# Will this change to a Trainium2 kernel pass its check?

The kernel runs 3 model parts in a row (pythia1b, helium, granmoe) on the 8 cores of one Trainium2 chip. It is written with Tile and Bass and kept as a source tree under src/, which a build step joins into one file. The check builds it, runs it in the instruction-level simulator with the race detector on, and compares the outputs with a reference. The source before the change passes.

## The change

~~~diff
--- a/src/common/banks.py
+++ b/src/common/banks.py
@@ -8,16 +8,15 @@
 class Banks:
     def __init__(self, nc):
         self.ring = [Bank(nc, i) for i in range(8)]
-        self.turn = 0
     def next(self, section):
-        bank = self.ring[self.turn % len(self.ring)]
-        self.turn += 1
+        bank = self.ring.pop(0)
+        self.ring.append(bank)
         section.banks[bank.tensor.name] = bank
         return bank
     def hold(self, section, n):
         held = [self.next(section) for _ in range(n)]
-        self.ring, self.turn = [bank for bank in self.ring if bank not in held], 0
+        self.ring = [bank for bank in self.ring if bank not in held]
         return held
     def release(self, held):
-        self.ring, self.turn = self.ring + held, 0
+        self.ring = self.ring + held
 
--- a/src/common/matmul.py
+++ b/src/common/matmul.py
@@ -1,3 +1,4 @@
+from src.common.names import P
 from src.common.order import wait
 def group(k, bank, out, pairs, *marks):
     nc = k.nc
@@ -6,4 +7,23 @@
     for i, (left, right) in enumerate(pairs):
         inst = nc.tensor.matmul(out, lhsT=left, rhs=right, start=i == 0, stop=i == last)
     return k.pe.up(inst)
+class Grid:
+    def __init__(self, k, s, count, cols, per=2):
+        self.k, self.count, self.cols, self.per = k, count, cols, per
+        self.banks = k.banks.hold(s, -(-count // per))
+        self.empty = list(self.banks)
+    def bank(self, i):
+        return self.banks[i // self.per]
+    def out(self, i, n=P):
+        at = self.cols * (i % self.per)
+        return self.bank(i).f[0:n, at:at + self.cols]
+    def add(self, i, left, right, last=False):
+        bank, nc = self.bank(i), self.k.nc
+        start = bank in self.empty
+        if start:
+            self.empty.remove(bank)
+            wait(nc.tensor, bank.free)
+        return nc.tensor.matmul(self.out(i, left.shape[-1]), lhsT=left, rhs=right, start=start, stop=last, skip_group_check=True)
+    def close(self):
+        self.k.banks.release(self.banks)
 
--- a/src/pythia1b/down.py
+++ b/src/pythia1b/down.py
@@ -1,21 +1,43 @@
 from src.common import evacuate, matmul
 from src.common.names import P
 from src.pythia1b.config import FF_TILES, HALF, HEAD_TILES
+LAST = 2
+def operands(k, half, d):
+    p = k.py
+    cols = slice(d * P, (d + 1) * P)
+    pairs = [(p.w_o[:, m, cols], p.mix[half][:, m, :]) for m in range(HEAD_TILES)]
+    return pairs + [(p.w_down[f // 2][:, f % 2, cols], p.hid[half][f][:]) for f in range(FF_TILES)]
 def tile(k, s, half, d, engine):
     nc, p = k.nc, k.py
     bank = k.banks.next(s)
-    cols = slice(d * P, (d + 1) * P)
-    pairs = [(p.w_o[:, m, cols], p.mix[half][:, m, :]) for m in range(HEAD_TILES)]
-    pairs += [(p.w_down[f // 2][:, f % 2, cols], p.hid[half][f][:]) for f in range(FF_TILES)]
-    done = matmul.group(k, bank, bank.f[:, 0:HALF], pairs)
+    done = matmul.group(k, bank, bank.f[:, 0:HALF], operands(k, half, d))
     there = evacuate.copy(k, engine or (nc.scalar if d // 2 % 2 else nc.vector), bank, done, p.part[half][d % 2][:, d // 2, :], bank.f[:, 0:HALF])
     s.frees(there, p.part[half][d % 2])
-    k.mark["down"] = there
     return done
+def used(k, s, half, done):
+    p = k.py
+    s.frees(done, p.w_o, *p.w_down, p.mix[half], *p.hid[half])
 def tiles(k, s, half, which, engine=None):
-    p = k.py
     for d in which:
         done = tile(k, s, half, d, engine)
-    s.frees(done, p.w_o, *p.w_down, p.mix[half], *p.hid[half])
+    used(k, s, half, done)
+    return done
+def grid(k, s, half, which):
+    nc, p = k.nc, k.py
+    made = matmul.Grid(k, s, len(which), HALF)
+    pairs = [operands(k, half, d) for d in which]
+    n = len(pairs[0])
+    for c in range(n - LAST):
+        for i, both in enumerate(pairs):
+            made.add(i, *both[c])
+    for i, both in enumerate(pairs):
+        for c in range(n - LAST, n):
+            inst = made.add(i, *both[c], c == n - 1)
+        if i % 2:
+            done, r = k.pe.up(inst), which[i - 1] // 2
+            out, src = p.part[half][which[i] % 2][:, r:r + 2, :], made.bank(i).f[:, 0:2 * HALF].rearrange("p (i t) -> p i t", i=2)
+            s.frees(evacuate.copy(k, nc.scalar if i // 2 % 2 else nc.vector, made.bank(i), done, out, src), p.part[half][which[i] % 2])
+    used(k, s, half, done)
+    made.close()
     return done
 
--- a/src/pythia1b/norm.py
+++ b/src/pythia1b/norm.py
@@ -69,9 +69,10 @@
         s.frees(done, p.split)
         s.frees(marks[-1], out)
     return marks
-def centre(k, bank, done, n, rows, tmp, weight, *marks):
+def centre(k, bank, src, done, rows, tmp, weight, *marks):
     nc, p = k.nc, k.py
+    n = src.shape[-1]
     wait(nc.vector, done, *marks)
-    bank.free = m = k.dve.up(nc.vector.scalar_tensor_tensor(out=tmp[:, 0:n], in0=p.mean[:, rows], scalar=weight, in1=bank.f[:, 0:n], op0=ALU.mult, op1=ALU.add))
+    bank.free = m = k.dve.up(nc.vector.scalar_tensor_tensor(out=tmp[:, 0:n], in0=p.mean[:, rows], scalar=weight, in1=src, op0=ALU.mult, op1=ALU.add))
     return k.dve.up(nc.vector.tensor_tensor(out=tmp[:, 0:n], in0=tmp[:, 0:n], in1=p.root[:, rows], op=ALU.mult), after=m)
 
--- a/src/pythia1b/project.py
+++ b/src/pythia1b/project.py
@@ -28,7 +28,7 @@
     tmp, column = p.tmp[slot % 2], p.folded[:, slot, 1:2]
     wait(nc.vector, done, k.mark.get(("tmp", slot % 2)))
     summed = k.dve.up(nc.vector.tensor_scalar(out=column, in0=bank.f[:, ROWS + 1:ROWS + 2], scalar1=bias, scalar2=scale, op0=ALU.add, op1=ALU.mult))
-    m = norm.centre(k, bank, done, ROWS, ALL, tmp, bank.f[:, ROWS:ROWS + 1], *spread)
+    m = norm.centre(k, bank, bank.f[:, 0:ROWS], done, ALL, tmp, bank.f[:, ROWS:ROWS + 1], *spread)
     wait(nc.scalar, m)
     there = k.act.up(nc.scalar.activation(out=out, in_=tmp[:], func=ACT.Identity, bias=column, scale=scale))
     k.mark["tmp", slot % 2] = there
--- a/src/pythia1b/up.py
+++ b/src/pythia1b/up.py
@@ -2,24 +2,49 @@
 from src.common.names import ACT, ALU, P
 from src.common.order import wait
 from src.pythia1b import norm
-from src.pythia1b.config import HALF, K, LATE, columns
-def product(k, s, half, f):
+from src.pythia1b.config import FF_TILES, HALF, K, LATE, columns
+SIDE_BY_SIDE = 8
+def operands(k, half, f, c):
     p = k.py
-    bank = k.banks.next(s)
     first = columns(half).start
     n = HALF + 2 if half == LATE else HALF
-    pairs = [(p.w_up[c // 4][:, c % 4, f * P:(f + 1) * P], p.hm[:, c, first:first + n]) for c in range(K)]
-    done = matmul.group(k, bank, bank.f[:, 0:n], pairs)
-    s.frees(done, p.hm, *p.w_up)
-    return bank, done
-def finish(k, s, half, f, bank, done):
+    return p.w_up[c // 4][:, c % 4, f * P:(f + 1) * P], p.hm[:, c, first:first + n]
+class Late:
+    def __init__(self, k, s):
+        self.k, self.s, self.done = k, s, 0
+        self.grid = matmul.Grid(k, s, FF_TILES, HALF + 2)
+    def steps(self, n):
+        for c in range(self.done, self.done + n):
+            for f in range(FF_TILES):
+                self.grid.add(f, *operands(self.k, LATE, f, c))
+        self.done += n
+    def finish(self):
+        k, s, grid = self.k, self.s, self.grid
+        assert self.done == SIDE_BY_SIDE
+        for both in zip(range(0, FF_TILES, 2), range(1, FF_TILES, 2)):
+            for f in both:
+                for c in range(SIDE_BY_SIDE, K):
+                    inst = grid.add(f, *operands(k, LATE, f, c), c == K - 1)
+            done = k.pe.up(inst)
+            for f in both:
+                finish(k, s, LATE, f, grid.bank(f), grid.out(f), done)
+        s.frees(done, k.py.hm, *k.py.w_up)
+        grid.close()
+def product(k, s, half, f):
+    bank = k.banks.next(s)
+    pairs = [operands(k, half, f, c) for c in range(K)]
+    out = bank.f[:, 0:HALF]
+    done = matmul.group(k, bank, out, pairs)
+    s.frees(done, k.py.hm, *k.py.w_up)
+    return bank, out, done
+def finish(k, s, half, f, bank, src, done):
     nc, p = k.nc, k.py
     pre, kept, m = p.pre[f % 4], p.folded[:, 6 + f, :], None
     if half == LATE:
         wait(nc.vector, done)
-        m = k.dve.up(nc.vector.tensor_tensor(out=kept, in0=bank.f[:, HALF:HALF + 2], in1=p.up_bias[:, f, :], op=ALU.add))
+        m = k.dve.up(nc.vector.tensor_tensor(out=kept, in0=src[:, HALF:HALF + 2], in1=p.up_bias[:, f, :], op=ALU.add))
         s.frees(m, p.up_bias)
-    m = norm.centre(k, bank, done, HALF, columns(half), pre, kept[:, 0:1], m, k.mark.get(("pre", f % 4)))
+    m = norm.centre(k, bank, src[:, 0:HALF], done, columns(half), pre, kept[:, 0:1], m, k.mark.get(("pre", f % 4)))
     wait(nc.scalar, m)
     there = k.act.up(nc.scalar.activation(out=p.hid[half][f][:], in_=pre[:], func=ACT.Gelu_apprx_tanh, bias=kept[:, 1:2], scale=1.0))
     k.mark["hid", half, f] = k.mark["pre", f % 4] = there
--- a/src/schedule.py
+++ b/src/schedule.py
@@ -53,26 +53,28 @@
     with Section(k) as s:
         k.stream.run(s, helium_load.gate_up(k, 0))
         rest = scores.emit(k, s)
-        up.tiles(k, s, LATE, (0,))
+        k.nc.scalar.preload_act_table(ACT.Gelu_apprx_tanh)
+        late = up.Late(k, s)
+        late.steps(2)
         project.turn_values(k, s)
         for one in rest:
             scores.divide(k, s, *one)
-        up.tiles(k, s, LATE, (1, 2))
+        late.steps(2)
         mix.turn(k, s, LATE)
-        up.tiles(k, s, LATE, (3,))
+        late.steps(2)
         mix.values(k, s, LATE)
-        up.tiles(k, s, LATE, (4,))
+        late.steps(1)
         mix.turn(k, s, EARLY)
-        up.tiles(k, s, LATE, (5,))
+        late.steps(1)
         mix.values(k, s, EARLY)
-        up.tiles(k, s, LATE, (6, 7))
+        late.finish()
         s.frees(k.mark["scores"], p.q, p.k)
     with Section(k) as s:
         tables.residual(k, s)
         rotation.spread(k, s)
     rotation.emit(k)
     with Section(k) as s:
-        down.tiles(k, s, LATE, EVEN)
+        down.grid(k, s, LATE, EVEN)
     k.x.scatter_parts(p.recv[LATE][0][:], p.part[LATE][0][:])
     values = granmoe_load.cache(k, "v")
     with Section(k) as s:
@@ -96,9 +98,9 @@
 def helium(k):
     nc, p = k.nc, k.py
     with Section(k) as s:
-        bank, done = up.product(k, s, EARLY, 7)
+        *product, done = up.product(k, s, EARLY, 7)
         gains = helium_norm.gains(k, s, 0)
-        up.finish(k, s, EARLY, 7, bank, done)
+        up.finish(k, s, EARLY, 7, *product, done)
         odd_weights(k, s, gains[0], done)
         nc.scalar.preload_act_table(ACT.Sqrt)
         wait(nc.scalar, done)
~~~

## Review

The change replaces the bank ring's turn counter, adds a Grid of shared PSUM banks in matmul.py, and reorders the work in up.py, down.py and schedule.py. First the old schedule.py: what runs between and around the LATE up tiles?

~~~text
$ cat -n src/schedule.py | sed -n '1,80p'
1	from src.common import rows, setup, warm
2	from src.common.exchange import Exchange
3	from src.common.kernel import Kernel
4	from src.common.names import ACT, ENG
5	from src.common.order import Section, wait
6	from src.granmoe import keys, load as granmoe_load, mix as granmoe_mix, norm as granmoe_norm, output, project as granmoe_project
7	from src.granmoe import rotation, scores as granmoe_scores
8	from src.granmoe.plan import Plan as GranmoePlan
9	from src.helium import down as helium_down, fold as helium_fold, gate, load as helium_load, norm as helium_norm
10	from src.helium.config import LAST
11	from src.helium.plan import Plan as HeliumPlan
12	from src.pythia1b import down, fold, load, mix, norm, project, scores, tables, up
13	from src.pythia1b.config import EARLY, LATE
14	from src.pythia1b.plan import Plan as PythiaPlan
15	EVEN, ODD = range(0, 16, 2), range(1, 16, 2)
16	def run(tc, ins, outs):
17	    k = Kernel(tc, ins, outs)
18	    setup.place(k)
19	    k.py, k.he, k.gr = PythiaPlan(k), HeliumPlan(k), GranmoePlan(k)
20	    targets = [*k.py.recv[LATE], *k.py.recv[EARLY], *k.py.y, k.gr.y1, *k.he.recv, k.gr.recv, *k.py.first_rows, *k.he.rows, k.py.rows[EARLY]]
21	    with tc.manual_schedule():
22	        setup.early(k)
23	        first_loads(k)
24	        k.x = Exchange(k, [t[:] for t in targets] + [k.py.late_rows[:, :, :, :]], 17)
25	        first_rows(k)
26	        attention_and_late_rows(k)
27	        late_exchange(k)
28	        helium(k)
29	        granmoe(k)
30	        ends(k)
31	        k.x.close()
32	    k.arena.close()
33	def first_loads(k):
34	    with Section(k) as s:
35	        load.rows(k, s)
36	        k.nc.scalar.preload_act_table(ACT.Sqrt)
37	        k.stream.batch(s, k.small[5], load.angles(k) + granmoe_load.angles(k), k.nc.scalar)
38	        k.stream.batch(s, k.small[0], k.vectors[0].loads(), k.nc.sync)
39	        k.stream.batch(s, k.small[1], k.vectors[1].loads(), k.nc.sync)
40	        wait(k.nc.gpsimd, k.mark["x", 2])
41	        s.frees(k.pool.up(k.nc.gpsimd.memset(k.py.seen[:], 0.0)), k.py.seen)
42	def first_rows(k):
43	    load.own_columns(k)
44	    with Section(k) as s:
45	        for name, marks in zip(("w_k", "w_q", "w_v"), (k.stream.run(s, w) for w in load.projections(k))):
46	            for i, mark in enumerate(marks):
47	                k.mark[name, i] = mark
48	        k.stream.run(s, load.weights(k))
49	        vectors, more = norm.emit(k, s)
50	        project.emit(k, s, vectors, more)
51	def attention_and_late_rows(k):
52	    p = k.py
53	    with Section(k) as s:
54	        k.stream.run(s, helium_load.gate_up(k, 0))
55	        rest = scores.emit(k, s)
56	        up.tiles(k, s, LATE, (0,))
57	        project.turn_values(k, s)
58	        for one in rest:
59	            scores.divide(k, s, *one)
60	        up.tiles(k, s, LATE, (1, 2))
61	        mix.turn(k, s, LATE)
62	        up.tiles(k, s, LATE, (3,))
63	        mix.values(k, s, LATE)
64	        up.tiles(k, s, LATE, (4,))
65	        mix.turn(k, s, EARLY)
66	        up.tiles(k, s, LATE, (5,))
67	        mix.values(k, s, EARLY)
68	        up.tiles(k, s, LATE, (6, 7))
69	        s.frees(k.mark["scores"], p.q, p.k)
70	    with Section(k) as s:
71	        tables.residual(k, s)
72	        rotation.spread(k, s)
73	    rotation.emit(k)
74	    with Section(k) as s:
75	        down.tiles(k, s, LATE, EVEN)
76	    k.x.scatter_parts(p.recv[LATE][0][:], p.part[LATE][0][:])
77	    values = granmoe_load.cache(k, "v")
78	    with Section(k) as s:
79	        wait(k.nc.sync, down.tiles(k, s, LATE, ODD[:4]))
80	        k.stream.run(s, values[:2])
~~~

The lines showed the old order: LATE tile 0 after scores.emit, tiles 1 to 5 between project.turn_values, mix.turn and mix.values, and tiles 6 and 7 after the last mix.values. Next order.py: how do Section, wait, frees and the counters record who frees a bank or a tile?

~~~text
$ cat -n src/common/order.py | sed -n '1,80p'
1	class Count:
2	    def __init__(self, tc, name):
3	        self.name, self.sem = name, tc.alloc_semaphore(name)
4	        self.n = 0
5	        self.entry = 0
6	        self.seen = {}
7	    def up(self, inst, after=None, by=1):
8	        if after is not None and after[1] > after[0].entry:
9	            inst.wait_op(after[0].sem, after[1] - after[0].entry, "sem-ge")
10	        inst.then_inc(self.sem, by)
11	        self.n += by
12	        return self, self.n
13	def flat(marks):
14	    for mark in marks:
15	        if isinstance(mark, list):
16	            yield from flat(mark)
17	        elif mark is not None:
18	            yield mark
19	def wait(engine, *marks):
20	    for mark in flat(marks):
21	        count, value = mark
22	        if value > count.entry and value > count.seen.get(engine, 0):
23	            engine.wait_ge(count.sem, value - count.entry)
24	            count.seen[engine] = value
25	class Section:
26	    def __init__(self, k):
27	        self.k, self.done, self.last, self.constants = k, {}, {}, {}
28	    def __enter__(self):
29	        for count in self.k.counts:
30	            count.entry = count.n
31	            count.seen = {}
32	        self.guard = self.k.tc.tile_critical(done=self.done)
33	        self.guard.__enter__()
34	        self.banks = {}
35	        self.k.section = self
36	        return self
37	    def frees(self, mark, *tensors):
38	        count, value = mark
39	        assert value > count.entry, "a mark from before this section"
40	        for t in tensors:
41	            before = self.last.get((t.name, count.name))
42	            self.last[t.name, count.name] = (count, max(value, before[1] if before else 0), t)
43	    def __exit__(self, *exc):
44	        if exc[0] is None:
45	            for bank in self.banks.values():
46	                for mark in flat([bank.free]):
47	                    if mark[1] > mark[0].entry:
48	                        self.frees(mark, bank.tensor)
49	            for count, value, t in self.last.values():
50	                self.done.setdefault((count.sem, value - count.entry), []).append(t[:])
51	            for count in self.k.counts:
52	                if count.n > count.entry:
53	                    self.done.setdefault((count.sem, count.n - count.entry), [])
54	            if self.done:
55	                self.done[next(iter(self.done))].extend(t[:] for t in self.constants.values())
56	            self.k.section = None
57	        return self.guard.__exit__(*exc)
~~~

order.py lines 19 to 24 and 45 to 53 show that a wait skips marks from before the section and that banks enter the section's done list by their last free mark. Which are the takers of banks in src/pythia1b, and what are the sizes HALF and K?

~~~text
$ grep -rnE 'banks\.|"down"|norm\.centre|FF_TILES|HALF =|HALF,|K =|ROWS =' src/pythia1b
src/pythia1b/down.py:3:from src.pythia1b.config import FF_TILES, HALF, HEAD_TILES
src/pythia1b/down.py:6:    bank = k.banks.next(s)
src/pythia1b/down.py:9:    pairs += [(p.w_down[f // 2][:, f % 2, cols], p.hid[half][f][:]) for f in range(FF_TILES)]
src/pythia1b/down.py:13:    k.mark["down"] = there
src/pythia1b/mix.py:3:from src.pythia1b.config import HALF, HEAD_TILES, LATE, Q, key_tiles
src/pythia1b/mix.py:6:    bank = k.banks.next(s)
src/pythia1b/mix.py:25:        bank = k.banks.next(s)
src/pythia1b/norm.py:20:    bank = k.banks.next(s)
src/pythia1b/norm.py:61:        bank = k.banks.next(s)
src/pythia1b/config.py:1:ROWS, K = 384, 16
src/pythia1b/config.py:2:HALF = 192
src/pythia1b/config.py:6:HEAD_TILES, FF_TILES = 2, 8
src/pythia1b/config.py:10:    return slice(half * HALF, half * HALF + HALF)
src/pythia1b/tables.py:6:    bank = k.banks.next(s)
src/pythia1b/tables.py:23:        bank = k.banks.next(s)
src/pythia1b/project.py:18:    banks = [k.banks.next(s) for _ in tiles]
src/pythia1b/project.py:31:    m = norm.centre(k, bank, done, ROWS, ALL, tmp, bank.f[:, ROWS:ROWS + 1], *spread)
src/pythia1b/project.py:41:    bank = k.banks.next(s)
src/pythia1b/plan.py:2:from src.pythia1b.config import FF_TILES, HALF, K, Q, ROWS
src/pythia1b/plan.py:27:        self.up_bias = a("const", 1760, "up_bias", [P, FF_TILES, 2], F32, (2, 6))
src/pythia1b/plan.py:44:        self.hid = [[a("hid", 3072 * (1 - h) + 384 * f, f"hid{h}{f}", [P, HALF], BF, (4, 5) if h else (6, 10)) for f in range(FF_TILES)] for h in range(2)]
src/pythia1b/fold.py:4:from src.pythia1b.config import HALF, columns
src/pythia1b/fold.py:18:    bank = k.banks.next(s)
src/pythia1b/up.py:5:from src.pythia1b.config import HALF, K, LATE, columns
src/pythia1b/up.py:8:    bank = k.banks.next(s)
src/pythia1b/up.py:22:    m = norm.centre(k, bank, done, HALF, columns(half), pre, kept[:, 0:1], m, k.mark.get(("pre", f % 4)))
src/pythia1b/scores.py:7:    bank = k.banks.next(s)
src/pythia1b/rotary.py:6:    bank = k.banks.next(s)
~~~

config.py gives HALF 192 and K 16, so two outputs of HALF + 2 columns end at 388 in a bank. Hazards named: a bank taken again before its reader is issued once four are held; the accumulate flag of the second output in a bank; the Gelu table order. In scores.py, what stays in a bank across issue order?

~~~text
$ cat -n src/pythia1b/scores.py | sed -n '1,70p'
1	from src.common import softmax
2	from src.common.order import wait
3	from src.pythia1b.config import HEAD_TILES, Q
4	def tile(k, s, i):
5	    nc, p = k.nc, k.py
6	    keys = 192 if i < 2 else 384
7	    bank = k.banks.next(s)
8	    out = bank.f[0:Q, 0:keys]
9	    wait(nc.tensor, bank.free)
10	    for m in range(HEAD_TILES):
11	        nc.tensor.matmul(out, lhsT=p.q[:, m, i * Q:(i + 1) * Q], rhs=p.k[:, m, 0:keys], start=m == 0, stop=False, skip_group_check=True)
12	    done = k.pe.up(nc.tensor.matmul(bank.f[0:Q, i * Q:keys], lhsT=k.use(k.ident)[0:Q, 0:Q], rhs=k.mask[:, 0:keys - i * Q], start=False, stop=True, skip_group_check=True))
13	    return bank, done, out, p.p[i][:, 0:keys], p.soft[:, i, :]
14	def powers(k, made):
15	    bank, done, out, p, soft = made
16	    return softmax.powers(k, bank, done, out, p, soft), p, soft
17	def divide(k, s, i, *powers_):
18	    k.mark["p", i] = there = softmax.divide(k, *powers_)
19	    s.frees(there, k.py.p[i], k.py.soft)
20	def emit(k, s):
21	    made = {i: tile(k, s, i) for i in (2, 3, 0, 1)}
22	    k.mark["scores"] = made[1][1]
23	    s.frees(made[1][1], k.mask)
24	    late = [(i, *powers(k, made[i])) for i in (2, 3)]
25	    early = []
26	    for i in range(2):
27	        divide(k, s, *late[i])
28	        early.append((i, *powers(k, made[i])))
29	    return early
~~~

mix.py takes banks at lines 6 and 25: in what order are its matmul, its reader and its marks issued?

~~~text
$ cat -n src/pythia1b/mix.py | sed -n '1,60p'
1	from src.common import evacuate, matmul, transpose
2	from src.common.names import P
3	from src.pythia1b.config import HALF, HEAD_TILES, LATE, Q, key_tiles
4	def turn(k, s, half):
5	    nc, p = k.nc, k.py
6	    bank = k.banks.next(s)
7	    pairs = []
8	    for h in range(2):
9	        for j, n in key_tiles(half):
10	            at = (3 * h + j) * Q
11	            pairs.append((bank.b[0:n, at:at + Q], p.p[2 * half + h][:, P * j:P * j + n]))
12	    done = transpose.into(k, bank, pairs, Q, k.mark["p", 2 * half], k.mark["p", 2 * half + 1])
13	    src = bank.b[:, 0:6 * Q].rearrange("p (h j q) -> p j h q", h=2, j=3)
14	    dst = p.pt[half][:].rearrange("p j (h q) -> p j h q", h=2)
15	    if half == LATE:
16	        there = evacuate.copy(k, nc.vector, bank, done, dst, src)
17	    else:
18	        for j, n in key_tiles(half):
19	            there = evacuate.copy(k, nc.vector, bank, done, dst[0:n, j], src[0:n, j])
20	    s.frees(done, p.p[2 * half], p.p[2 * half + 1])
21	    k.mark["pt", half] = there
22	def values(k, s, half):
23	    nc, p = k.nc, k.py
24	    for m in range(HEAD_TILES):
25	        bank = k.banks.next(s)
26	        pairs = [(p.v[0:n, j, m * P:(m + 1) * P], p.pt[half][0:n, j, :]) for j, n in key_tiles(half)]
27	        done = matmul.group(k, bank, bank.f[:, 0:HALF], pairs, k.mark["pt", half], k.mark["values"])
28	        there = evacuate.copy(k, nc.scalar, bank, done, p.mix[half][:, m, :], bank.f[:, 0:HALF])
29	    k.mark["mix", half] = there
30	    s.frees(there, p.mix[half])
31	    s.frees(done, p.v, p.pt[half])
~~~

scores.emit issues every softmax.powers before it returns, at lines 24 to 28, and each bank of mix.py is read by an evacuate.copy issued before the next is taken. In project.py, how does turn_values use its bank and set the mark values?

~~~text
$ cat -n src/pythia1b/project.py | sed -n '1,60p'
1	from src.common import evacuate, matmul, transpose
2	from src.common.names import ACT, ALU, P
3	from src.common.order import wait
4	from src.pythia1b import norm, rotary, tables
5	from src.pythia1b.config import K, ROWS, SCALE
6	ALL = slice(0, ROWS)
7	ON_ACT = (6, 9, 12, 15)
8	N = ROWS + 2
9	def gain(k, out, name, c, engine):
10	    nc, p = k.nc, k.py
11	    wait(engine, *(k.mark["xt", i, c // 8] for i in range(3)))
12	    if engine is nc.scalar:
13	        return k.act.up(engine.activation(out=out[:, c, ALL], in_=p.xt[:, c, :], func=ACT.Copy, scale=k.col(name, c)))
14	    return k.dve.up(nc.vector.tensor_scalar_mul(out[:, c, ALL], p.xt[:, c, :], k.col(name, c)))
15	def products(k, s, name, tiles, marks=None):
16	    nc, p = k.nc, k.py
17	    w = {"w_k": p.w_k, "w_q": p.w_q, "w_v": p.w_v}[name]
18	    banks = [k.banks.next(s) for _ in tiles]
19	    wait(nc.tensor, *(bank.free for bank in banks))
20	    for c in range(K):
21	        wait(nc.tensor, marks and marks[c], k.mark[name, c // 4])
22	        for bank, m in zip(banks, tiles):
23	            inst = nc.tensor.matmul(bank.f[:, 0:N], lhsT=w[:, c, m * P:(m + 1) * P], rhs=p.ha[:, c, :], start=c == 0, stop=c == K - 1)
24	    done = k.pe.up(inst)
25	    return [(bank, done) for bank in banks]
26	def finish(k, s, slot, bank, done, out, bias, scale, spread):
27	    nc, p = k.nc, k.py
28	    tmp, column = p.tmp[slot % 2], p.folded[:, slot, 1:2]
29	    wait(nc.vector, done, k.mark.get(("tmp", slot % 2)))
30	    summed = k.dve.up(nc.vector.tensor_scalar(out=column, in0=bank.f[:, ROWS + 1:ROWS + 2], scalar1=bias, scalar2=scale, op0=ALU.add, op1=ALU.mult))
31	    m = norm.centre(k, bank, done, ROWS, ALL, tmp, bank.f[:, ROWS:ROWS + 1], *spread)
32	    wait(nc.scalar, m)
33	    there = k.act.up(nc.scalar.activation(out=out, in_=tmp[:], func=ACT.Identity, bias=column, scale=scale))
34	    k.mark["tmp", slot % 2] = there
35	    s.frees(summed, p.folded)
36	    s.frees(m, p.mean, p.root)
37	    s.frees(there, tmp, p.folded)
38	    return there
39	def turn_values(k, s):
40	    nc, p = k.nc, k.py
41	    bank = k.banks.next(s)
42	    pairs = [(bank.b[:, P * (2 * i + j):P * (2 * i + j + 1)], p.vt[:, j, P * i:P * (i + 1)]) for i in range(3) for j in range(2)]
43	    done = transpose.into(k, bank, pairs, P)
44	    there = evacuate.copy(k, nc.vector, bank, done, p.v[:].rearrange("p i e -> p (i e)"), bank.b[:, 0:6 * P])
45	    s.frees(done, p.vt)
46	    s.frees(there, p.v)
47	    k.mark["values"] = there
48	def emit(k, s, vectors, more):
49	    nc, p = k.nc, k.py
50	    for engine in (nc.vector, nc.scalar):
51	        wait(engine, vectors)
52	    ready = [gain(k, p.ha, "pythia1b_g_a", c, nc.scalar if c in ON_ACT else nc.vector) for c in range(K)]
53	    wait(nc.tensor, more)
54	    keys = products(k, s, "w_k", (0, 1), ready)
55	    stats = norm.statistics(k, 1), norm.statistics_on_act(k, s)
56	    for c in range(K):
57	        hm = gain(k, p.hm, "pythia1b_g_m", c, nc.vector)
58	        if c == 7:
59	            split = norm.root(k, s, *stats)
60	    vectors = k.vectors[1].turn(s)
~~~

Still open is the accumulate flag, since Grid sets start for one output of two in a bank. Where do the documents explain start, stop and the zeroing of a PSUM bank?

~~~text
$ grep -rnE 'start=|zero region|pending|accumulat|skip_group_check' docs
(library or docs, not printed)
~~~

06-advanced-details.md lines 154 and 155 of docs describe that on TRN2 start clears the written bits, but no data, of the whole bank in the 32-partition quadrants it writes, and that a matmul without start overwrites where a bit is clear and accumulates where it is set. Who takes, holds or releases banks in src/helium?

~~~text
$ grep -rnE 'banks\b|"down"|banks\.hold|banks\.release' src/helium
src/helium/down.py:7:    bank = k.banks.next(s)
src/helium/norm.py:28:    bank = k.banks.next(s)
src/helium/gate.py:13:    banks = k.banks.hold(s, len(FF))
src/helium/gate.py:18:        for f, bank in enumerate(banks):
src/helium/gate.py:25:    for f, bank in enumerate(banks):
src/helium/gate.py:30:    k.banks.release(banks)
src/helium/gate.py:31:    return list(zip(banks, marks))
src/helium/fold.py:17:    bank = k.banks.next(s)
~~~

The list shows gate.py as the one holder in src/helium, releasing at line 30 before it returns the banks. In gate.py, are the banks read after the release?

~~~text
$ cat -n src/helium/gate.py | sed -n '1,60p'
1	from src.common.names import ACT, ALU, P
2	from src.common.order import wait
3	from src.helium.config import FF, K, ROWS
4	LAST = 4
5	def step(k, f, out, i):
6	    nc, p, n = k.nc, k.he, FF[f]
7	    j, r = divmod(i, 8)
8	    for h, w in enumerate((p.w_gate, p.w_up)):
9	        inst = nc.tensor.matmul(out[0:n, ROWS * h:ROWS * (h + 1)], lhsT=w[j][:, r, P * f:P * f + n], rhs=p.h[j][:, r, :], start=i + h == 0, stop=i == K - 1, skip_group_check=True)
10	    return inst
11	def products(k, s, gains, between):
12	    nc, p = k.nc, k.he
13	    banks = k.banks.hold(s, len(FF))
14	    for i in range(K - LAST):
15	        if i in between:
16	            between[i](k.pe.up(inst))
17	        wait(nc.tensor, gains[i], k.mark.get(("weights", i)))
18	        for f, bank in enumerate(banks):
19	            if i == 0:
20	                wait(nc.tensor, bank.free)
21	            inst = step(k, f, bank.f, i)
22	    between[K - LAST](k.pe.up(inst))
23	    wait(nc.tensor, *gains[K - LAST:], k.mark["weights", K - LAST])
24	    marks = []
25	    for f, bank in enumerate(banks):
26	        for i in range(K - LAST, K):
27	            inst = step(k, f, bank.f, i)
28	        marks.append(k.pe.up(inst))
29	    s.frees(marks[-1], *p.w_gate, *p.w_up, *p.h)
30	    k.banks.release(banks)
31	    return list(zip(banks, marks))
32	def scale(k, f, bank, done, root):
33	    nc, p, n = k.nc, k.he, FF[f]
34	    g, u = p.g[f % 2], p.u[f % 2]
35	    wait(nc.vector, done, root, k.mark.get(("g", f % 2)))
36	    m = k.dve.up(nc.vector.tensor_tensor(out=g[0:n], in0=bank.f[0:n, 0:ROWS], in1=p.root[0:n], op=ALU.mult))
37	    wait(nc.scalar, m)
38	    b = k.act.up(nc.scalar.activation(out=g[0:n], in_=g[0:n], func=ACT.Silu))
39	    bank.free = k.dve.up(nc.vector.tensor_tensor(out=u[0:n], in0=bank.f[0:n, ROWS:2 * ROWS], in1=p.root[0:n], op=ALU.mult))
40	    return b, bank.free
41	def multiply(k, s, f, *marks):
42	    nc, p, n = k.nc, k.he, FF[f]
43	    g, u = p.g[f % 2], p.u[f % 2]
44	    wait(nc.vector, *marks)
45	    there = k.dve.up(nc.vector.tensor_tensor(out=p.hid[f][0:n], in0=g[0:n], in1=u[0:n], op=ALU.mult))
46	    k.mark["g", f % 2] = there
47	    s.frees(there, p.hid[f], g, u, p.root)
48	def finish(k, s, made, root):
49	    before = None
50	    for f, (bank, done) in enumerate(made):
51	        marks = scale(k, f, bank, done, root)
52	        if before:
53	            multiply(k, s, *before)
54	        before = (f, *marks)
55	    multiply(k, s, *before)
~~~

gate.py releases at line 30 before finish reads. In banks.py, with Bank: which views f and b does a bank have, and how is its tensor placed?

~~~text
$ cat -n src/common/banks.py | sed -n '1,25p'
1	from src.common.names import BF, F32, P
2	class Bank:
3	    def __init__(self, nc, i):
4	        self.tensor = nc.alloc_psum_tensor(f"bank{i}", [P, 512], F32)
5	        self.f = self.tensor[:]
6	        self.b = self.tensor[:].bitcast(BF)
7	        self.free = None
8	class Banks:
9	    def __init__(self, nc):
10	        self.ring = [Bank(nc, i) for i in range(8)]
11	        self.turn = 0
12	    def next(self, section):
13	        bank = self.ring[self.turn % len(self.ring)]
14	        self.turn += 1
15	        section.banks[bank.tensor.name] = bank
16	        return bank
17	    def hold(self, section, n):
18	        held = [self.next(section) for _ in range(n)]
19	        self.ring, self.turn = [bank for bank in self.ring if bank not in held], 0
20	        return held
21	    def release(self, held):
22	        self.ring, self.turn = self.ring + held, 0
~~~

In docs/trainium-docs/memories/02-psum.md, over which region does start clear the written bits, and does a second output in the same bank change that?

~~~text
$ cat -n docs/trainium-docs/memories/02-psum.md | sed -n '1,80p'
(library or docs, not printed)
~~~

02-psum.md lines 13 and 14 close the flag: start clears the bits of the whole bank for the quadrants written, so the second output overwrites first and then accumulates. In softmax.py, which activation functions and waits do powers and divide issue around the new Gelu preload, and on which engines?

~~~text
$ cat -n src/common/softmax.py | sed -n '1,40p'
1	from src.common.names import ACT, AX
2	from src.common.order import wait
3	def powers(k, bank, ready, scores, out, stat, scale=1.0):
4	    nc = k.nc
5	    wait(nc.vector, ready)
6	    if scale == 1.0:
7	        m = k.dve.up(nc.vector.reduce_max(out=stat[:, 0:1], in_=scores, axis=AX.X, negate=True))
8	    else:
9	        m = k.dve.up(nc.vector.reduce_max(out=stat[:, 3:4], in_=scores, axis=AX.X))
10	        m = k.dve.up(nc.vector.tensor_scalar_mul(stat[:, 0:1], stat[:, 3:4], -scale), after=m)
11	    wait(nc.scalar, m)
12	    bank.free = k.act.up(nc.scalar.activation(out=out, in_=scores, func=ACT.Exp, bias=stat[:, 0:1], scale=scale, accum_out=stat[:, 1:2]))
13	    return bank.free
14	def divide(k, m, out, stat):
15	    nc = k.nc
16	    wait(nc.vector, m)
17	    m = k.dve.up(nc.vector.reciprocal(out=stat[:, 2:3], in_=stat[:, 1:2]))
18	    return k.dve.up(nc.vector.tensor_scalar_mul(out, out, stat[:, 2:3]), after=m)
19	def diagonal(k, m, out, ident, stat):
20	    nc = k.nc
21	    wait(nc.vector, m)
22	    m = k.dve.up(nc.vector.reciprocal(out=stat[:, 2:3], in_=stat[:, 1:2]))
23	    return k.dve.up(nc.vector.tensor_scalar_mul(out, ident, stat[:, 2:3]), after=m)
~~~

softmax.divide uses the vector engine alone, so Exp comes ahead of the preload.

## Verdict

1. The change packs two outputs in a bank, holds four banks for Late and for down.grid, moves the LATE finish behind mix.values, and rotates the ring by pop.
2. Accumulate flag: start comes once per bank; by 02-psum.md lines 13 and 14 a start clears the bits of the whole bank in the quadrants it writes, so the second output, on the same partitions, overwrites first; gate.py line 9 has the same pattern. Two outputs of 194 columns end at 388 of 512 (config.py line 2, banks.py line 4).
3. Bank reuse: under the hold, turn_values (project.py 41 to 44) and mix.py 6 to 28 issue their reader before the next take; scores.py 21 to 28 issue every powers before the hold. gate.py releases before finish, which takes no bank.
4. Overwrite: Grid waits for bank.free; the later centre replaces it, and order.py 45 to 48 hands it on.
5. Block: softmax.divide and mix need no LATE product, so the tensor engine's waits look to earlier work.
6. Values: both loops keep the order of c; in down.grid the slots are i - 1 and i, as d // 2 was.
7. Heaviest risk: bank order between sections through Tile's done list stays partly open; the mechanism is unchanged, so a pass is likely.

Forecast: passes.

## The check

~~~text
tile_stack_pythia1b_helium_granmoe.py: 49 modules, 1606 lines
Relative error of output 0 in the simulator: 3.685e-03
Relative error of output 1 in the simulator: 4.546e-03
Relative error of output 2 in the simulator: 4.601e-03
1 passed
~~~

## What the pass rests on

The check passed with errors of 3.685e-03, 4.546e-03 and 4.601e-03, so none of the named hazards made this run fail. The choice tested now is the start flag given once per bank in Grid.add of src/common/matmul.py. With start given once per output instead, does the first output of each bank lose its first term?

Grid keeps a list of empty banks, so start is true for the first of two outputs in a bank and false for the second, whose cleared bits make its first write an overwrite. Given per output, the start of the second output clears the bits of the whole bank after the first output wrote its product for c = 0. The next matmul of the first output, at c = 1, should then overwrite that product, so each even LATE tile of Late and each first output of down.grid lacks one term. No order is lost, so wrong values should follow.

~~~diff
--- a/src/common/matmul.py
+++ b/src/common/matmul.py
@@ -11,7 +11,7 @@
     def __init__(self, k, s, count, cols, per=2):
         self.k, self.count, self.cols, self.per = k, count, cols, per
         self.banks = k.banks.hold(s, -(-count // per))
-        self.empty = list(self.banks)
+        self.empty = list(range(count))
     def bank(self, i):
         return self.banks[i // self.per]
     def out(self, i, n=P):
@@ -19,9 +19,9 @@
         return self.bank(i).f[0:n, at:at + self.cols]
     def add(self, i, left, right, last=False):
         bank, nc = self.bank(i), self.k.nc
-        start = bank in self.empty
+        start = i in self.empty
         if start:
-            self.empty.remove(bank)
+            self.empty.remove(i)
             wait(nc.tensor, bank.free)
         return nc.tensor.matmul(self.out(i, left.shape[-1]), lhsT=left, rhs=right, start=start, stop=last, skip_group_check=True)
     def close(self):
~~~

Wrong values are likely: the build and the run should finish without a race or a deadlock, and the comparison should fail on output 0 with an error far above 3.685e-03; the later outputs are likely off as well.

~~~text
tile_stack_pythia1b_helium_granmoe.py: 49 modules, 1606 lines
Relative error of output 0 in the simulator: 1.114e-01
Relative error of output 1 in the simulator: 1.803e-01
Relative error of output 2 in the simulator: 1.781e-01
E   AssertionError: relative error 1.113846e-01 > 2e-2 in output 0
E   assert 0.11138457793859455 < 0.02
1 failed
~~~

## Why

The change passes with two interleaved outputs per PSUM bank: Grid.add in src/common/matmul.py gives start only on the first matmul into each held bank. By 02-psum.md, on TRN2 a start clears the has_written bits, not the data, of the whole bank in the 32-partition quadrants it writes; a matmul without start overwrites where a bit is clear and accumulates where it is set. With start given per output, the run ended in wrong values: 1.114e-01 on output 0 against 3.685e-03. That try altered Late and down.grid together, so their shares are not isolated, nor do the runs isolate the held banks or the bank.free waits. In these runs, a second start on the same partitions of a bank whose first output was still accumulating failed, while one start for both interleaved outputs held.

Read before the verdict: src/schedule.py:1-80, src/common/order.py:1-80, src/pythia1b/scores.py:1-70, src/pythia1b/mix.py:1-60, src/pythia1b/project.py:1-60, src/helium/gate.py:1-60, src/common/banks.py:1-25, docs/trainium-docs/memories/02-psum.md:1-80, src/common/softmax.py:1-40.
